# Will this change to a Trainium2 kernel pass its check?

The kernel runs 3 model parts in a row (gemma1b, dsv2, olmo1) on the 8 cores of one Trainium2 chip. It is written with Tile and Bass and kept as a source tree under src/, which a build step joins into one file. The check builds it, runs it in the instruction-level simulator with the race detector on, and compares the outputs with a reference. The source before the change passes.

## The change

~~~diff
--- a/src/common/consts.py
+++ b/src/common/consts.py
@@ -26,6 +26,8 @@
     "eps": (CONST + 7424, [128, 6], F32),
     "ones32": (CONST + 7456, [128, 1], F32),
     "weights2": (CONST + 7488, [128, 2], BF16),
+    **{f"prb{i}": (160000 + 32 * i, [16, 2], BF16) for i in range(7)},
+    "prbg": (CONST + 7520, [128, 8, 2], BF16),
     "cs1": (CONST + 5536, [128, 2, 48], BF16),
     "csq": (CONST + 5728, [128, 2, 192], BF16),
     "y0t": (CONST + 6528, [128, 9, 48], BF16),
--- a/src/common/exchange.py
+++ b/src/common/exchange.py
@@ -17,6 +17,17 @@
         self._send(i, mine, repeat=pattern)
     def scatter(self, i, mine, pattern="R p S n t -> S p R n t"):
         self._send(i, mine, rearrange=pattern)
+    def probe(self, base, mine, every):
+        tc, cc = self.tc, self.cc
+        for arm in tc.SwitchCoreId(engines=[mybir.EngineType.Pool], n=128):
+            rank = arm.logical % 8
+            if rank:
+                pid, rid, mask = _route(arm, 0)
+                cc.remote_dma(every[rank - 1][:16], mine, remote_sem=cc.sems[base + rank - 1], pid=pid, routing_id=rid, dma_engine_mask=mask)
+            else:
+                phys = [logical_to_physical_core_id(arm.logical + r, arm.node_id_4) for r in range(8)]
+                for r in range(1, 8):
+                    cc.wait_inc(cc.sems[base + r - 1], get_dma_mask_from_physical(phys[r], phys[0]).bit_count(), acquire=[every[r - 1][:16]], block_collective=True)
     def last_send(self):
         return self.cc.last_trigger
     def to_rank0(self, i, mine, place):
--- a/src/schedule.py
+++ b/src/schedule.py
@@ -92,6 +92,10 @@
     down0, down1 = g_layer.lower_loads(env, g)
     more = d_layer.attention_loads(env, d)
     stream.run(([more["w_kv"]], down0, down1, [more["w_q"]], [more["w_lift"]], more["w_o"]))
+    P = [getattr(env.c, f"prb{i}") for i in range(7)]
+    with Round(env.tc, [p[:] for p in P] + [env.c.prbg[:]]) as r:
+        r.gather(7, env.c.ones[:, 0:2], "R p t -> S p R t")
+        r.probe(0, d.wkv[:16, 0, 0:2], P)
     d_ffn.prepare(env, d.gate0, d.gate1, d.up0)
     d_keys.prepare(env, d)
     keys = d_layer.fold_kv(env, d, lambda i: range(3 * i - 12, 3 * i - 9) if i >= 4 else ())
~~~

## Review

The diff adds a method probe and a second Round before d_ffn.prepare. This look opens src/common/exchange.py, the file of the second hunk: which semaphores do gather and _send use, and how does Round start and end?

~~~text
$ cat -n src/common/exchange.py | sed -n '1,80p'
1	from concourse import mybir
2	from concourse.libnrt import get_dma_mask_from_physical, logical_to_physical_core_id, PhysicalAddress
3	CHIP = [list(range(8))]
4	class Round:
5	    def __init__(self, tc, into):
6	        self.tc, self.into = tc, into
7	    def __enter__(self):
8	        self.ctx = self.tc.collective(replica_groups=CHIP, shared_outs=self.into, sems=len(self.into))
9	        self.cc = self.ctx.__enter__()
10	        return self
11	    def __exit__(self, *exc):
12	        return self.ctx.__exit__(*exc)
13	    def _send(self, i, mine, **how):
14	        count = self.cc.remote_dma_broadcast_einops(self.into[i], mine, remote_sem=self.cc.sems[i], **how)
15	        self.cc.wait_inc(self.cc.sems[i], count, acquire=[self.into[i]])
16	    def gather(self, i, mine, pattern="R p n t -> S p R n t"):
17	        self._send(i, mine, repeat=pattern)
18	    def scatter(self, i, mine, pattern="R p S n t -> S p R n t"):
19	        self._send(i, mine, rearrange=pattern)
20	    def last_send(self):
21	        return self.cc.last_trigger
22	    def to_rank0(self, i, mine, place):
23	        tc, cc, every = self.tc, self.cc, self.into[i]
24	        for arm in tc.SwitchCoreId(engines=[mybir.EngineType.Pool], n=128):
25	            rank = arm.logical % 8
26	            if rank:
27	                pid, rid, mask = _route(arm, 0)
28	                cc.remote_dma(place(rank), mine, remote_sem=cc.sems[i], pid=pid, routing_id=rid, dma_engine_mask=mask)
29	            else:
30	                phys = [logical_to_physical_core_id(arm.logical + r, arm.node_id_4) for r in range(8)]
31	                total = sum(get_dma_mask_from_physical(p, phys[0]).bit_count() for p in phys[1:])
32	                cc.wait_inc(cc.sems[i], total, acquire=[every])
33	def _route(arm, rank):
34	    phys = logical_to_physical_core_id(arm.logical - arm.logical % 8 + rank, arm.node_id_4)
35	    to = PhysicalAddress.from_phys(phys, node_id=arm.node_id_4)
36	    return to.pnc, to.rid, get_dma_mask_from_physical(int(arm) % 128, phys)
37	def on_rank0(tc, body):
38	    for arm in tc.SwitchCoreId(engines=[mybir.EngineType.SP], n=128):
39	        if arm.logical % 8 == 0:
40	            body()
~~~

Round opens tc.collective with sems equal to len(into), 8 in the new case; to_rank0 waits on rank 0 once, on one semaphore, for the total of all senders and without block_collective, while the probe waits once for each sender on a semaphore of its own. The diff places tiles from src/common/consts.py at CONST + 7520 and at 160000. This look asks which table entries lie near those offsets.

~~~text
$ cat -n src/common/consts.py | sed -n '1,75p'
1	import math
2	from concourse import mybir
3	from src.common.arena import BF16, CONST, F32
4	ALU, ACT = mybir.AluOpType, mybir.ActivationFunctionType
5	FAR = -1e30
6	D1, D2 = math.sqrt(1152.0), math.sqrt(2048.0)
7	GAINS = {
8	    "gemma1b_g_a": (0, 9, 1.0, 1.0), "gemma1b_g_a2": (9, 9, 1.0, D1), "gemma1b_g_m": (18, 9, 1.0, D1), "gemma1b_g_m2": (27, 9, 1.0, D1),
9	    "gemma1b_g_kn": (36, 2, 0.0, 16.0), "gemma1b_g_qn": (38, 2, 0.0, 1.0),
10	    "dsv2_g_a": (40, 16, 0.0, 1.0), "dsv2_g_m": (56, 16, 0.0, D2), "dsv2_g_c": (72, 4, 0.0, math.sqrt(512.0)), "olmo1_g_a": (76, 16, 0.0, D2),
11	}
12	LATER = 40
13	ROWS = 94
14	TABLE = {
15	    "ident": (CONST, [128, 128], BF16),
16	    "ones": (CONST + 256, [128, 128], BF16),
17	    "ident32": (CONST + 512, [128, 128], F32),
18	    "turn32": (CONST + 1024, [128, 128], BF16),
19	    "turn64": (CONST + 1280, [128, 128], BF16),
20	    "gain": (CONST + 1536, [128, ROWS], F32),
21	    "mask1": (CONST + 1920, [128, 2, 384], BF16),
22	    "mask2": (CONST + 3456, [128, 2, 256], BF16),
23	    "cos2": (CONST + 4480, [128, 256], BF16),
24	    "sin2": (CONST + 4992, [128, 256], BF16),
25	    "pos": (CONST + 5504, [128, 6], F32),
26	    "eps": (CONST + 7424, [128, 6], F32),
27	    "ones32": (CONST + 7456, [128, 1], F32),
28	    "weights2": (CONST + 7488, [128, 2], BF16),
29	    "cs1": (CONST + 5536, [128, 2, 48], BF16),
30	    "csq": (CONST + 5728, [128, 2, 192], BF16),
31	    "y0t": (CONST + 6528, [128, 9, 48], BF16),
32	}
33	EPS = [1152 * 1e-6, 256 * 1e-12, 2048 * 1e-6, 512 * 1e-12, 1e-6]
34	LOG_EXP, GELU, SILU = "natural_log_exp_and_others", "gelu_apprx_tanh_and_others", "silu_and_others"
35	def gain(c, name):
36	    first, rows, _, _ = GAINS[name]
37	    return c.gain[:, first : first + rows]
~~~

The method probe runs from src/schedule.py, the file of the third hunk. This look asks what stands before and after the insertion point.

~~~text
$ cat -n src/schedule.py | sed -n '55,130p'
55	    norm, *gains = setup.first_gains(env.ins, t)
56	    for loads in ([norm], [wk0], [wk1], gains):
57	        stream.batch(*loads, queue=nc.scalar)
58	    rows = g_entry.own_rows(env.ins, g, pid), g_entry.query_rows(env.ins, g, pid)
59	    stream.run(([rows[0]], setup.own_angles(env.ins, t, pid), [wv], [rows[1]], [wq], setup.query_angles(env.ins, env.c, t, pid)))
60	    setup.identity(nc, env.lanes, env.c, t)
61	    with Round(tc, [g.kvall[:], g.ysums0[:], g.ysums1[:], g.hall0[:], g.hall1[:], g.hallc[:]]) as r:
62	        g_entry.own(env, g, t)
63	        setup.fill_gains(nc, env.lanes, env.arena, env.c, t)
64	        setup.fill_own(nc, env.lanes, env.arena, env.c, t)
65	        g_keys.run(env, g, t)
66	        r.gather(0, g.kvo[:])
67	        stream.sent(env.lanes)
68	        stream.gate()
69	        lifts = g_layer.lift_loads(env, g)
70	        stream.run(([wo], [lifts[0]], [lifts[1]]))
71	        setup.fill_queries(nc, env.lanes, env.arena, env.c, t)
72	        setup.mask(nc, env.lanes, env.c, t)
73	        g_queries.run(env, g)
74	        g_entry.residual(env, g)
75	        g_scores.run(env, g)
76	        setup.load_rest(nc, env.ins, env.c, t)
77	        g_mix.run(env, g)
78	        r.scatter(1, g.yhead0[:])
79	        r.scatter(2, g.yhead1[:])
80	        stream.sent(env.lanes)
81	        stream.gate()
82	        stream.batch(lifts[2])
83	        g_attn_out.run(env, g)
84	        r.gather(3, g.h20[:])
85	        r.gather(4, g.h21[:])
86	        stream.sent(env.lanes, [g.pause])
87	        r.gather(5, g.h2c[:])
88	        setup.fill_rest(nc, env.lanes, env.arena, env.c, t)
89	def gemma_ffn(env, g, d):
90	    stream = env.stream
91	    stream.gate()
92	    down0, down1 = g_layer.lower_loads(env, g)
93	    more = d_layer.attention_loads(env, d)
94	    stream.run(([more["w_kv"]], down0, down1, [more["w_q"]], [more["w_lift"]], more["w_o"]))
95	    d_ffn.prepare(env, d.gate0, d.gate1, d.up0)
96	    d_keys.prepare(env, d)
97	    keys = d_layer.fold_kv(env, d, lambda i: range(3 * i - 12, 3 * i - 9) if i >= 4 else ())
98	    queries = d_layer.fold_q(env, d, lambda i: (i - 2,) if 2 <= i < 8 else range(6, 9) if i == 8 else ())
99	    g_ffn.first(env, g, keys, queries)
100	def dsv2_attention(env, d, g, o):
101	    nc, tc, stream = env.nc, env.tc, env.stream
102	    lifts = d_layer.lift_loads(env, d)
103	    with Round(tc, [g.sumsa0[:], g.sumsa1[:], d.yall0[:], d.yall1[:], d.latall[:]]) as r:
104	        r.scatter(0, g.parta0[:])
105	        r.scatter(1, g.parta1[:])
106	        stream.sent(env.lanes)
107	        stream.gate()
108	        stream.batch(lifts[0])
109	        g_ffn.lift_piece(env, g, 0, 4)
110	        nc.scalar.preload_act_table_set(LOG_EXP)
111	        g_fold.run(env, g, False, d.y0a)
112	        r.gather(2, d.y0a[:, :FOLDED, :])
113	        r.gather(3, d.y0a[:, FOLDED:, :])
114	        d_latent.run(env, d)
115	        r.gather(4, d.lat[:])
116	        stream.sent(env.lanes, [g.pause])
117	        stream.gate()
118	        stream.run([load] for load in lifts[1:3])
119	        nc.scalar.preload_act_table_set(GELU)
120	        g_ffn.lift_piece(env, g, 4, 7, banks=(3, 4, 6))
121	        d_ffn.prepare(env, d.up1)
122	        d_ffn.prepare_lower(env, d)
123	        stream.batch(lifts[3])
124	        nc.scalar.preload_act_table_set(LOG_EXP)
125	        d_queries.squares(env, d)
126	        d_queries.products(env, d, 0)
127	        d_queries.products(env, d, 1)
128	        d_queries.turn(env, d)
129	        d_keys.rotary(env, d)
130	        d_keys.run(env, d)
~~~

The insertion stands after stream.run of the w_kv, down and w_q loads and before d_ffn.prepare at line 95, and it sends to tiles prbg at CONST + 7520 and prb0 to prb6 at 160000. Both come from the arena that consts.py imports at its line 3. This look asks the value of CONST, the end of the region and how allocation works.

~~~text
$ cat -n src/common/arena.py | sed -n '1,70p'
1	from types import SimpleNamespace
2	from concourse import mybir
3	BF16, F32 = mybir.dt.bfloat16, mybir.dt.float32
4	CONST, WORK, WEIGHT, END = 0, 7616, 61696, 212800
5	class Arena:
6	    def __init__(self, nc, stack):
7	        self.nc = nc
8	        self.base = -(-nc.sbuf_base // 64) * 64
9	        self.slab = stack.enter_context(nc.sbuf_tensor("arena", [128, END // 4], F32, align_bytes=64))
10	        assert nc.sbuf_base - self.base >= END, (nc.sbuf_base, self.base)
11	        self.banks = [stack.enter_context(nc.psum_tensor(f"bank{i}", [128, 512], F32)) for i in range(8)]
12	    def lay(self, prefix, table):
13	        out = {}
14	        for name, (at, shape, dtype) in table.items():
15	            size = 2 if dtype == BF16 else 4
16	            for n in shape[1:]:
17	                size *= n
18	            assert at % 32 == 0 and at + size <= END, (prefix, name, at, size)
19	            out[name] = self.nc.alloc_sbuf_tensor_at(f"{prefix}_{name}", shape, dtype, offset=self.base + at)
20	        return SimpleNamespace(**out)
21	def half(bank):
22	    return bank[:, :].bitcast(BF16)
~~~

The tile prb0 lies at 160000 and the source of the probe is d.wkv, of the dsv2 layer. This look asks, in src/dsv2/plan.py, which tiles of that layer cover 160000 to 160224; the path is taken from the d tiles of src/schedule.py and is likely the layer plan.

~~~text
$ cat -n src/dsv2/plan.py | sed -n '1,80p'
1	from src.common.arena import BF16, CONST, F32, WEIGHT as W, WORK as A
2	TABLE = {
3	    "wkv": (W + 69312, [128, 16, 576], BF16),
4	    "wq": (W + 87744, [128, 16, 384], BF16),
5	    "wqr": (W + 100032, [128, 9, 128], BF16),
6	    "lift": (W + 104128, [128, 4, 512], BF16),
7	    "wo": (W + 108224, [128, 2, 2048], BF16),
8	    "gate0": (W + 116480, [128, 5568], BF16),
9	    "gate1": (W + 127616, [128, 5568], BF16),
10	    "up0": (W, [128, 5568], BF16),
11	    "up1": (W + 11136, [128, 5568], BF16),
12	    "down0": (W + 22272, [128, 6, 1024], BF16),
13	    "down1": (W + 34560, [128, 6, 1024], BF16),
14	    "wkr": (A + 25152, [128, 9, 128], BF16),
15	    "wtmp": (A + 39712, [128, 2, 576], F32),
16	    "y0a": (CONST + 5536, [128, 9, 32], BF16),
17	    "yall0": (W + 138752, [128, 8, 5, 32], BF16),
18	    "yall1": (W + 141312, [128, 8, 4, 32], BF16),
19	    "sqall": (W + 143360, [128, 9, 256], BF16),
20	    "rsq": (A + 53952, [128, 2], F32),
21	    "xga": (A + 13280, [128, 16, 6], F32),
22	    "xgb": (A + 13664, [128, 16, 26], F32),
23	    "sq": (A + 15328, [128, 9, 32], BF16),
24	    "sqa": (A + 15328, [128, 16, 6], BF16),
25	    "sqb": (A + 15520, [128, 16, 26], BF16),
26	    "lv": (A + 13280, [128, 4, 256], BF16),
27	    "rs": (A + 17376, [128, 32], F32),
28	    "lat": (A + 17504, [128, 5, 32], BF16),
29	    "latg": (A + 17824, [128, 4, 32], F32),
30	    "lsq": (A + 18336, [128, 4, 32], BF16),
31	    "lrs": (A + 18592, [128, 32], F32),
32	    "mixa": (A + 18720, [128, 2, 48], BF16),
33	    "mixb": (A + 18912, [128, 2, 208], BF16),
34	    "latall": (A + 29920, [128, 8, 5, 32], BF16),
35	    "q": (A + 32480, [128, 3, 256], BF16),
36	    "kn": (A + 34016, [128, 2, 256], BF16),
37	    "kr": (A + 16352, [128, 2, 256], BF16),
38	    "v": (A + 36064, [128, 2, 256], BF16),
39	    "t": (A + 47008, [128, 2, 256], F32),
40	    "kt": (A + 20736, [128, 2, 256], F32),
41	    "sm": (W + 146944, [128, 4, 256], F32),
42	    "st": (A + 53888, [128, 16], F32),
43	    "p": (W + 138752, [128, 4, 256], BF16),
44	    "inv": (W + 140800, [128, 2, 256], F32),
45	    "pt": (W + 144896, [128, 2, 2, 256], BF16),
46	    "partx": (A + 37088, [128, 8, 16, 6], BF16),
47	    "part0": (A + 38624, [128, 8, 8, 26], BF16),
48	    "part1": (A + 41952, [128, 8, 8, 26], BF16),
49	    "sumsx": (A + 22848, [128, 8, 16, 6], BF16),
50	    "sums0": (A + 24384, [128, 8, 8, 26], BF16),
51	    "sums1": (A + 27712, [128, 8, 8, 26], BF16),
52	    "x1": (A + 32480, [128, 16, 32], F32),
53	    "h2a": (A + 16352, [128, 16, 6], BF16),
54	    "h2b0": (A + 16544, [128, 8, 26], BF16),
55	    "h2b1": (A + 16960, [128, 8, 26], BF16),
56	    "hall2a": (A + 3328, [128, 8, 16, 6], BF16),
57	    "hall2b0": (A + 4864, [128, 8, 8, 26], BF16),
58	    "hall2b1": (A + 8192, [128, 8, 8, 26], BF16),
59	    "ha": (A + 17504, [128, 16, 48], BF16),
60	    "hb0": (A + 37088, [128, 8, 208], BF16),
61	    "hb1": (A + 40416, [128, 8, 208], BF16),
62	    "act": (A + 34560, [128, 3, 208], F32),
63	    "hida": (A + 19744, [128, 6, 48], BF16),
64	    "hidb": (A, [128, 6, 208], BF16),
65	    "parta": (A + 23232, [128, 8, 16, 6], BF16),
66	    "sumsa": (A + 24768, [128, 8, 16, 6], BF16),
67	    "partb0": (A + 37920, [128, 8, 8, 26], BF16),
68	    "partb1": (A + 41248, [128, 8, 8, 26], BF16),
69	    "sumsb0": (A + 44576, [128, 8, 8, 26], BF16),
70	    "sumsb1": (A + 47904, [128, 8, 8, 26], BF16),
71	    "y1t": (A + 51232, [128, 16, 32], BF16),
72	    "nat0": (A + 23232, [128, 1024], BF16),
73	    "nat1": (A + 20736, [128, 1024], BF16),
74	}
~~~

WORK is 7616 and WEIGHT 61696, and lay adds the base to each offset without an overlap check. prb0 at 160000 is WEIGHT + 98304, and wq runs from WEIGHT + 87744 for 16*384*2 = 12288 bytes to WEIGHT + 100032, so prb0 to prb6 lie inside wq. prbg runs from 7520 to 7552, below WORK. Hazard one: the probe overwrites wq. This look asks where src/dsv2/queries.py, the likely reader, reads wq.

~~~text
$ cat -n src/dsv2/queries.py | sed -n '1,50p'
1	from src.common import norms
2	from src.common.consts import ACT, ALU
3	from src.dsv2.config import FOLDED, GEMMA_TILES as G, SCALE, TILES
4	ORDER = ((0, 1, 2), (2, 0, 1))
5	def products(env, m, half):
6	    nc, b = env.nc, env.banks
7	    y = (m.yall0, m.yall1)[half]
8	    with env.lanes.section("dsv2.queries", [y, m.wq, m.wqr, *b[:3]]) as s:
9	        for n in ORDER[half]:
10	            for j in range(y.shape[2]):
11	                k = FOLDED * half + j
12	                w = m.wqr[:, k, :] if n == 2 else m.wq[:, k, 192 * n : 192 * n + 128]
13	                last = nc.tensor.matmul(b[n][:, :256], w, y[:, :, j, :], start=k == 0, stop=k == G - 1)
14	        s.pe.up(last)
15	def squares(env, m):
16	    with env.lanes.section("dsv2.squares", [m.yall0, m.yall1, m.sqall]) as s:
17	        for y, tiles in ((m.yall0, slice(0, FOLDED)), (m.yall1, slice(FOLDED, G))):
18	            s.dve.up(env.nc.vector.tensor_tensor(m.sqall[:, tiles, :].rearrange("p k (c j) -> p c k j", c=8), y[:], y[:], ALU.mult))
19	def _roots(env, s, m, bank):
20	    nc, c = env.nc, env.c
21	    for q in range(2):
22	        for k in range(G):
23	            twice = k + G < TILES
24	            last = nc.tensor.matmul(bank[:, q : q + 1], m.sqall[:, k, 128 * q : 128 * q + 128], c.weights2[:, twice : twice + 1], start=k == 0, stop=k == G - 1)
25	    return s.pe.up(last)
26	def turn(env, m):
27	    nc, c, b = env.nc, env.c, env.banks
28	    uses = [m.q, m.t, m.sqall, m.rsq, c.turn32, c.cos2, c.sin2, c.weights2, c.eps, *b[:4], b[7]]
29	    with env.lanes.section("dsv2.turn", uses) as s:
30	        pe, act, dve, pool = s.pe, s.act, s.dve, s.pool
31	        wide, order = (lambda ap: ap.rearrange("p (c j) -> p c j", c=8)), (lambda ap: ap.rearrange("p (j c) -> p c j", c=8))
32	        got = act.up(nc.scalar.activation(m.q[:, 2, :], b[2][:, :256], ACT.Copy, scale=SCALE))
33	        sums = _roots(env, s, m, b[7])
34	        nc.tensor.wait_ge(act.sem, got)
35	        swapped = pe.up(nc.tensor.matmul(b[3][:, :256], c.turn32[:, :], m.q[:, 2, :], start=True, stop=True))
36	        nc.gpsimd.wait_ge(act.sem, got)
37	        with_cos = pool.up(nc.gpsimd.tensor_tensor(wide(m.t[:, 0, :]), wide(m.q[:, 2, :]), order(c.cos2[:]), ALU.mult))
38	        nc.vector.wait_ge(pe.sem, swapped)
39	        t = dve.up(nc.vector.tensor_tensor(wide(m.t[:, 1, :]), wide(b[3][:, :256]), order(c.sin2[:]), ALU.mult))
40	        for n in (0, 1):
41	            act.up(nc.scalar.activation(m.q[:, n, :], b[n][:, :256], ACT.Copy, scale=SCALE))
42	        root = norms.root(nc, s, m.rsq[:], b[7][:, 0:2], c.eps[:, 4:5], (pe, sums), scale=1.0 / 2048)
43	        nc.vector.wait_ge(dve.sem, t)
44	        nc.vector.wait_ge(pool.sem, with_cos)
45	        dve.up(nc.vector.tensor_tensor(m.q[:, 2, :], m.t[:, 0, :], m.t[:, 1, :], ALU.add))
46	        s.free(act, root, m.rsq)
~~~

The diff adds writes of the prb tiles inside wq, after the line 94 load of src/schedule.py. This look asks for lines in src that name d.wq or w_q, with fold_q. The other hazards still open are the semaphore indices and block_collective.

~~~text
$ grep -rnE 'd\.wq\b|w_q\b|d\.wqr|def fold_q|d\.wkv|block_collective|to_rank0|def own_rows' src
src/olmo1/layer.py:9:        "qkv": [(m.wq, rows("w_q")), (m.wk, rows("w_k")), (m.wv, rows("w_v"))],
src/main.py:8:        "gemma1b_w_q": (None, heads), "gemma1b_w_o": (heads, None),
src/main.py:10:        "dsv2_w_q": columns, "dsv2_w_lift": columns, "dsv2_w_o": rows,
src/main.py:12:        "olmo1_w_q": columns, "olmo1_w_k": columns, "olmo1_w_v": columns, "olmo1_w_o": columns,
src/gemma1b/layer.py:7:    return (m.wk0, k[:, :EARLY, :]), (m.wk1, k[:, EARLY:, :]), (m.wq, runs("w_q")), (m.wv, runs("w_v")), (m.wo, rows(env, "w_o"))
src/gemma1b/entry.py:6:def own_rows(ins, m, pid):
src/schedule.py:94:    stream.run(([more["w_kv"]], down0, down1, [more["w_q"]], [more["w_lift"]], more["w_o"]))
src/schedule.py:178:        r.to_rank0(6, g.nat[:48, :], g_output.place(y0))
src/schedule.py:207:        r.to_rank0(7, d.nat0[:32, :], g_output.place(y1[0]))
src/schedule.py:211:        r.to_rank0(8, d.nat1[:32, :], g_output.place(y1[1]))
src/schedule.py:213:        r.to_rank0(9, o.y[:48, :], o_output.place(o.rows))
src/common/exchange.py:22:    def to_rank0(self, i, mine, place):
src/dsv2/layer.py:7:    loads = {name: (w, rows(env, name)) for w, name in ((m.wkv, "w_kv"), (m.wq, "w_q"), (m.lift, "w_lift"))}
src/dsv2/layer.py:30:def fold_q(env, m, tiles):
~~~

Of the hazards, the wait with block_collective and the blocking order on the Pool engine still stand open, because the probe in the diff passes block_collective=True where to_rank0 passes nothing. This look asks where lib defines wait_inc.

~~~text
$ grep -rnE 'block_collective|def wait_inc|def collective\b' lib/concourse
(library or docs, not printed)
~~~

products reads wq at columns 192*n to 192*n+128 for k below G, and src/dsv2/layer.py line 7 pairs wq with w_q. prb0 sits at byte 98304 - 87744 = 10560 of wq, row 13 of 768 bytes. This look asks whether fold_kv and fold_q read row 13 and from what columns.

~~~text
$ cat -n src/dsv2/layer.py | sed -n '1,60p'
1	from src.common.consts import ACT, ALU, gain
2	from src.common.stream import pieces
3	from src.dsv2.config import GEMMA_TILES as G, TILES
4	def rows(env, name):
5	    return env.ins["dsv2_" + name].rearrange("(k p) n -> p k n", p=128)
6	def attention_loads(env, m):
7	    loads = {name: (w, rows(env, name)) for w, name in ((m.wkv, "w_kv"), (m.wq, "w_q"), (m.lift, "w_lift"))}
8	    loads["w_o"] = pieces(m.wo, rows(env, "w_o"), (1,))
9	    return loads
10	def _fold(nc, s, m, c, w, k, freed, parts):
11	    g = lambda k: gain(c, "dsv2_g_a")[:, k : k + 1]
12	    if k + G < TILES:
13	        term = m.wtmp[:, k % 2, : w.shape[2]]
14	        if k - 2 in freed:
15	            nc.scalar.wait_ge(s.dve.sem, freed[k - 2])
16	        nc.vector.wait_ge(s.act.sem, s.act.up(nc.scalar.activation(term, w[:, k + G, :], ACT.Copy, scale=g(k + G))))
17	    for to, columns in parts:
18	        if k + G < TILES:
19	            ins = nc.vector.scalar_tensor_tensor(to, columns(w[:, k, :]), g(k), columns(term), ALU.mult, ALU.add)
20	        else:
21	            ins = nc.vector.tensor_scalar(to, columns(w[:, k, :]), g(k), None, ALU.mult)
22	        freed[k] = s.dve.up(ins)
23	def fold_kv(env, m, tiles):
24	    freed = {}
25	    def work(s, i):
26	        for k in tiles(i):
27	            rotary = m.wkr[:, k, :].rearrange("p (r e) -> p r e", r=2), lambda ap: ap[:, 512:576].unsqueeze(1).to_broadcast([128, 2, 64])
28	            _fold(env.nc, s, m, env.c, m.wkv, k, freed, [(m.wkv[:, k, :512], lambda ap: ap[:, :512]), rotary])
29	    return (m.wkv, m.wkr, m.wtmp, env.c.gain), work
30	def fold_q(env, m, tiles):
31	    freed = {}
32	    heads = lambda ap: ap.rearrange("p (h e) -> p h e", h=2)
33	    def work(s, i):
34	        for k in tiles(i):
35	            rotary = heads(m.wqr[:, k, :]), lambda ap: heads(ap)[:, :, 128:192]
36	            _fold(env.nc, s, m, env.c, m.wq, k, freed, [(heads(m.wq[:, k, :])[:, :, :128], lambda ap: heads(ap)[:, :, :128]), rotary])
37	    return (m.wq, m.wqr, m.wtmp, env.c.gain), work
38	def lift_loads(env, m):
39	    out = []
40	    for name, tensors in (("w_gate", (m.gate0, m.gate1)), ("w_up", (m.up0, m.up1))):
41	        for i, t in enumerate(tensors):
42	            out.append((t, rows(env, name)[:, 8 * i : 8 * i + 8, :], t[:, : 8 * 684].rearrange("p (k n) -> p k n", k=8)))
43	    return out
44	def lower_loads(env, m):
45	    out = []
46	    for i, t in enumerate((m.down0, m.down1)):
47	        down = env.ins["dsv2_w_down"][:, 1024 * i : 1024 * i + 1024]
48	        out.append([(t, down[:640, :].rearrange("(k p) n -> p k n", p=128), t[:, :5, :]), (t, down[640:, :], t[:44, 5, :])])
49	    return out
~~~

The grep in lib pointed to lib/concourse/tile.py, lines 607 to 806, for wait_inc and block_collective, and to lib/concourse/open_sends.py line 656. This look asks what the blocking wait does on Pool and whether it holds later sends.

~~~text
$ cat -n lib/concourse/tile.py | sed -n '727,806p'
(library or docs, not printed)
~~~

fold_q reads row k + 9 of wq whole, so row 13 goes into k = 4 and row 14 into k = 5. prb0 to prb5 lie from column 288 to 369 of row 13, prb6 at row 14, column 0. A wait with block_collective executes on Pool and holds later sends, signals and waits of its own collective. This look asks whether lib refuses or reports a read whose bytes another tensor has since overwritten.

~~~text
$ grep -rnE '(stale|clobber|overwritten|another tensor|other tensor|last written (by|through)|different tensor).*(read|tensor|raise|buffer)|class \w*(Stale|Clobber|Owner)\w*' lib/concourse
(library or docs, not printed)
~~~

The grep pointed to lib/concourse/bass_interp_rust.pyi, lines 461 to 462: by default a read of bytes last written through another tensor raises. The order of the wq load and the probe remains open. src/dsv2/layer.py line 2 imports src.common.stream; this look asks whether stream.run issues the wq load at once or keeps it for after the probe.

~~~text
$ cat -n src/common/stream.py | sed -n '1,60p'
1	class Stream:
2	    DEPTH = 8
3	    def __init__(self, tc):
4	        self.tc, self.turn = tc, 0
5	        self.sems = [tc.alloc_semaphore(f"stream{i}") for i in range(self.DEPTH)]
6	        self.left, self.ticks, self.need = tc.alloc_semaphore("left"), 0, 0
7	    def sent(self, lanes, pause=()):
8	        with lanes.section("sent", list(pause[:1])) as s:
9	            s.pool.up(self.tc.nc.gpsimd.nop())
10	            for t in pause:
11	                self.tc.nc.gpsimd.wait_ge(s.pool.sem, s.pool.n)
12	                s.pool.up(self.tc.nc.gpsimd.memset(t[:], 0.0))
13	            self.tc.nc.gpsimd.nop().then_inc(self.left, 1)
14	        self.ticks += 1
15	    def gate(self):
16	        self.need = self.ticks
17	    def batch(self, *loads, queue=None):
18	        queue = queue or self.tc.nc.sync
19	        sem = self.sems[self.turn % self.DEPTH]
20	        loads = list(loads)
21	        tensors = list({id(load[0]): load[0] for load in loads}.values())
22	        with self.tc.tile_critical(name=f"load{self.turn}", done={(sem, 16 * len(loads)): [t[:] for t in tensors]}):
23	            if self.need:
24	                queue.wait_ge(self.left, self.need)
25	                self.need = 0
26	            for tensor, source, *dst in loads:
27	                queue.dma_start(dst[0] if dst else tensor[:], source).then_inc(sem, 16)
28	        self.turn += 1
29	    def run(self, batches):
30	        for loads in batches:
31	            self.batch(*loads)
32	def pieces(tensor, source, cuts, dst=None):
33	    dst = tensor[:] if dst is None else dst
34	    edges = [0, *cuts, source.shape[1]]
35	    return [(tensor, source[:, a:z, :], dst[:, a:z, :]) for a, z in zip(edges, edges[1:])]
~~~

The stream.py lines answered the order question: run calls batch, which writes out each dma_start within its call, so in program order the wq load precedes the probe. The bytes overlap: wq covers WEIGHT + 87744 to WEIGHT + 100032, and prb0 starts at WEIGHT + 98304. The check now has to show whether the read of wq in fold_q raises.

## Verdict

1. The change adds a Round before d_ffn.prepare: a gather into prbg and sends from ranks 1 to 7 into prb0 to prb6 of rank 0.
2. prbg occupies 7520 to 7552; weights2 ends at 7492 and WORK starts at 7616, so it is free in the printed tables.
3. prb0 lies at 160000 = WEIGHT 61696 + 98304. wq starts at WEIGHT + 87744 and has 16 * 384 * 2 = 12288 bytes, so it ends at WEIGHT + 100032. Arena.lay checks alignment and END, not overlap. prb0 begins at byte 10560 of wq: row 13 (13 * 768 = 9984), column 288. prb6 begins at byte 10752, row 14, column 0.
4. Before, nothing in this step wrote wq between its load at schedule.py line 94 and fold_q. stream.batch writes out that load within its call, so in program order the probe follows it.
5. fold_q follows at line 98. _fold reads w[:, k + G, :] whole; G is likely 9 (nine rows of wqr), so k = 4 reads row 13 and k = 5 row 14. An ordering wait does not restore the weights. The interpreter's stub says that a read of another tensor's bytes raises by default.
6. Semaphores: slots 0 to 6 each have one sender, slot 7 the gather. The blocking Pool wait counts sends that likely need nothing held behind it. open_sends.py line 656 was not opened, so a refusal stays open but weighs less.
7. The risk that weighs most is the read of wq on rank 0: bad read.

Forecast: bad read.

## The check

~~~text
tile_stack_gemma1b_dsv2_olmo1.py: 48 modules, 1997 lines
E   concourse.bass_interp.WorkerFailure: Worker process crashed during simulation: 1 (exit code 1)
E   Worker 1 raised RuntimeError: Attempt to read data for sbuf tensor timed_kernel/dsv2_wq_185 (id: 98) accessed memory that's potentially conflicting with
E     - timed_kernel/const_prb0_108 (debug: Some(OpDebugInfo(OpDebugInfoData { op_name: None, tensorizer_id: None, filename: Some("tile_stack_gemma1b_dsv2_olmo1.py"), lineno: Some(22), bass_funcname: Some("common_arena__Arena.lay"), kernel_name: Some("test_tile_stack_gemma1b_dsv2_olmo1:timed_kernel"), 
E     - timed_kernel/const_prb1_109 (debug: Some(OpDebugInfo(OpDebugInfoData { op_name: None, tensorizer_id: None, filename: Some("tile_stack_gemma1b_dsv2_olmo1.py"), lineno: Some(22), bass_funcname: Some("common_arena__Arena.lay"), kernel_name: Some("test_tile_stack_gemma1b_dsv2_olmo1:timed_kernel"), 
E     - timed_kernel/const_prb2_110 (debug: Some(OpDebugInfo(OpDebugInfoData { op_name: None, tensorizer_id: None, filename: Some("tile_stack_gemma1b_dsv2_olmo1.py"), lineno: Some(22), bass_funcname: Some("common_arena__Arena.lay"), kernel_name: Some("test_tile_stack_gemma1b_dsv2_olmo1:timed_kernel"), 
E     - timed_kernel/const_prb3_111 (debug: Some(OpDebugInfo(OpDebugInfoData { op_name: None, tensorizer_id: None, filename: Some("tile_stack_gemma1b_dsv2_olmo1.py"), lineno: Some(22), bass_funcname: Some("common_arena__Arena.lay"), kernel_name: Some("test_tile_stack_gemma1b_dsv2_olmo1:timed_kernel"), 
E     - timed_kernel/const_prb4_112 (debug: Some(OpDebugInfo(OpDebugInfoData { op_name: None, tensorizer_id: None, filename: Some("tile_stack_gemma1b_dsv2_olmo1.py"), lineno: Some(22), bass_funcname: Some("common_arena__Arena.lay"), kernel_name: Some("test_tile_stack_gemma1b_dsv2_olmo1:timed_kernel"), 
E     - timed_kernel/const_prb5_113 (debug: Some(OpDebugInfo(OpDebugInfoData { op_name: None, tensorizer_id: None, filename: Some("tile_stack_gemma1b_dsv2_olmo1.py"), lineno: Some(22), bass_funcname: Some("common_arena__Arena.lay"), kernel_name: Some("test_tile_stack_gemma1b_dsv2_olmo1:timed_kernel"), 
E    [len(self.mem_ids) = 216]
E   caused by RuntimeError: in instruction I-1397: OpDebugInfo(OpDebugInfoData { op_name: None, tensorizer_id: None, filename: Some("tile_stack_gemma1b_dsv2_olmo1.py"), lineno: Some(89), bass_funcname: Some("common_order__Engine.__getattr__.<locals>.call"), kernel_name: Some("test_tile_stack_gemma1b_dsv2_olmo1:timed_kernel"), 
1 failed
~~~

## Finding the cause

The message names dsv2_wq, read while its bytes belong to const_prb0 to const_prb5, and this agrees with the offsets read before. The cure is a place for prb0 to prb6 that holds no live tensor. This look asks, for the gemma1b plan first, which entries use WEIGHT offsets from 138000 up or CONST bytes.

~~~text
$ grep -rnE '^ +.*\((W|WEIGHT|CONST|A|WORK)\b.*(BF16|F32)\)|import .*(WEIGHT|CONST)' src/gemma1b
src/gemma1b/plan.py:1:from src.common.arena import BF16, CONST, F32, WEIGHT as W, WORK as A
src/gemma1b/plan.py:3:    "wk0": (W, [128, 4, 256], BF16),
src/gemma1b/plan.py:4:    "wk1": (W + 2048, [128, 5, 256], BF16),
src/gemma1b/plan.py:5:    "wv": (W + 4608, [128, 9, 256], BF16),
src/gemma1b/plan.py:6:    "wq": (W + 9216, [128, 9, 256], BF16),
src/gemma1b/plan.py:7:    "wo": (W + 13824, [128, 2, 1152], BF16),
src/gemma1b/plan.py:8:    "gate": (W + 22080, [128, 9, 864], BF16),
src/gemma1b/plan.py:9:    "up0": (W + 37632, [128, 4, 864], BF16),
src/gemma1b/plan.py:10:    "up1": (W + 44544, [128, 5, 864], BF16),
src/gemma1b/plan.py:11:    "down0": (W + 53184, [128, 7, 640], BF16),
src/gemma1b/plan.py:12:    "down1": (W + 62144, [128, 7, 512], BF16),
src/gemma1b/plan.py:13:    "xo": (A, [128, 1152], BF16),
src/gemma1b/plan.py:14:    "xt": (A + 2304, [128, 9, 48], F32),
src/gemma1b/plan.py:15:    "sq": (A + 4032, [128, 9, 48], BF16),
src/gemma1b/plan.py:16:    "xg": (A + 4896, [128, 9, 48], F32),
src/gemma1b/plan.py:17:    "rs": (A + 49600, [128, 48], F32),
src/gemma1b/plan.py:18:    "kprod": (A + 6624, [128, 4, 48], F32),
src/gemma1b/plan.py:19:    "ksq": (A + 7392, [128, 2, 48], BF16),
src/gemma1b/plan.py:20:    "krs": (A + 7584, [128, 48], F32),
src/gemma1b/plan.py:21:    "kvo": (A + 7776, [128, 4, 48], BF16),
src/gemma1b/plan.py:22:    "kvall": (A + 8160, [128, 8, 4, 48], BF16),
src/gemma1b/plan.py:23:    "xgo": (A + 11232, [128, 9, 48], BF16),
src/gemma1b/plan.py:24:    "xq": (W + 69312, [128, 2, 1152], BF16),
src/gemma1b/plan.py:25:    "sqq": (W + 73920, [128, 9, 192], BF16),
src/gemma1b/plan.py:26:    "xgq": (A + 20544, [128, 9, 192], BF16),
src/gemma1b/plan.py:27:    "vt": (A + 47008, [128, 2, 384], BF16),
src/gemma1b/plan.py:28:    "v": (A + 43168, [128, 3, 256], BF16),
src/gemma1b/plan.py:29:    "qprod": (A + 15168, [128, 4, 192], F32),
src/gemma1b/plan.py:30:    "qsq": (A + 18240, [128, 2, 192], BF16),
src/gemma1b/plan.py:31:    "rq": (A + 19008, [128, 2], F32),
src/gemma1b/plan.py:32:    "rs2": (A + 19072, [128, 48], F32),
src/gemma1b/plan.py:33:    "pause": (W + 79744, [128, 1024], BF16),
src/gemma1b/plan.py:34:    "qt": (A + 19776, [128, 2, 192], BF16),
src/gemma1b/plan.py:35:    "sm": (A + 20544, [128, 2, 384], F32),
src/gemma1b/plan.py:36:    "p": (A + 23616, [128, 2, 384], BF16),
src/gemma1b/plan.py:37:    "inv": (A + 25152, [128, 192], F32),
src/gemma1b/plan.py:38:    "qraw": (A + 25920, [128, 2, 192], F32),
src/gemma1b/plan.py:39:    "kraw": (A + 27456, [128, 2, 48], F32),
src/gemma1b/plan.py:40:    "pt": (A + 28224, [128, 3, 192], BF16),
src/gemma1b/plan.py:41:    "st": (A + 29376, [128, 16], F32),
(66 lines in all)
~~~

The gemma1b look covers one layer. This look asks the same of src/olmo1, the third model part: which offsets do its entries use, and from which bytes of CONST and WEIGHT?

~~~text
$ grep -rnE 'CONST|W \+|\(W,|WEIGHT' src/olmo1
src/olmo1/plan.py:1:from src.common.arena import BF16, F32, WEIGHT as W, WORK as A
src/olmo1/plan.py:3:    **{f"k{i}": (W + 71424 + 6144 * i, [128, 24, 128], BF16) for i in range(4)},
src/olmo1/plan.py:4:    "v": (W + 46848, [128, 96, 128], BF16),
src/olmo1/plan.py:5:    "wq": (W + 96000, [128, 16, 256], BF16),
src/olmo1/plan.py:6:    "wk": (W + 104192, [128, 16, 256], BF16),
src/olmo1/plan.py:7:    "wv": (W + 138752, [128, 16, 256], BF16),
src/olmo1/plan.py:8:    "wo0": (W + 112384, [128, 8, 256], BF16),
src/olmo1/plan.py:9:    "wo1": (W + 146944, [128, 8, 256], BF16),
~~~

The layer plans may not hold every placement. This look asks which other lines under src/common and beside it place tensors by CONST, WEIGHT or END, or call lay, so that a free place can be judged.

~~~text
$ grep -rnE 'CONST|WEIGHT|\bEND\b|\.lay\(|alloc_sbuf_tensor|sbuf_tensor\(' src
src/olmo1/plan.py:1:from src.common.arena import BF16, F32, WEIGHT as W, WORK as A
src/gemma1b/plan.py:1:from src.common.arena import BF16, CONST, F32, WEIGHT as W, WORK as A
src/gemma1b/plan.py:52:    "x1b": (CONST + 1920, [128, 9, 16], F32),
src/schedule.py:39:    g = env.arena.lay("gemma", g_plan.TABLE)
src/schedule.py:40:    d = env.arena.lay("dsv2", d_plan.TABLE)
src/schedule.py:41:    o = env.arena.lay("olmo", o_plan.TABLE)
src/common/arena.py:4:CONST, WORK, WEIGHT, END = 0, 7616, 61696, 212800
src/common/arena.py:9:        self.slab = stack.enter_context(nc.sbuf_tensor("arena", [128, END // 4], F32, align_bytes=64))
src/common/arena.py:10:        assert nc.sbuf_base - self.base >= END, (nc.sbuf_base, self.base)
src/common/arena.py:18:            assert at % 32 == 0 and at + size <= END, (prefix, name, at, size)
src/common/arena.py:19:            out[name] = self.nc.alloc_sbuf_tensor_at(f"{prefix}_{name}", shape, dtype, offset=self.base + at)
src/common/setup.py:3:from src.common.arena import BF16, F32, WEIGHT, half
src/common/setup.py:7:AT = WEIGHT + 138752
src/common/setup.py:24:    t = arena.lay("setup", TEMPS)
src/common/consts.py:3:from src.common.arena import BF16, CONST, F32
src/common/consts.py:15:    "ident": (CONST, [128, 128], BF16),
src/common/consts.py:16:    "ones": (CONST + 256, [128, 128], BF16),
src/common/consts.py:17:    "ident32": (CONST + 512, [128, 128], F32),
src/common/consts.py:18:    "turn32": (CONST + 1024, [128, 128], BF16),
src/common/consts.py:19:    "turn64": (CONST + 1280, [128, 128], BF16),
src/common/consts.py:20:    "gain": (CONST + 1536, [128, ROWS], F32),
src/common/consts.py:21:    "mask1": (CONST + 1920, [128, 2, 384], BF16),
src/common/consts.py:22:    "mask2": (CONST + 3456, [128, 2, 256], BF16),
src/common/consts.py:23:    "cos2": (CONST + 4480, [128, 256], BF16),
src/common/consts.py:24:    "sin2": (CONST + 4992, [128, 256], BF16),
src/common/consts.py:25:    "pos": (CONST + 5504, [128, 6], F32),
src/common/consts.py:26:    "eps": (CONST + 7424, [128, 6], F32),
src/common/consts.py:27:    "ones32": (CONST + 7456, [128, 1], F32),
src/common/consts.py:28:    "weights2": (CONST + 7488, [128, 2], BF16),
src/common/consts.py:30:    "prbg": (CONST + 7520, [128, 8, 2], BF16),
src/common/consts.py:31:    "cs1": (CONST + 5536, [128, 2, 48], BF16),
src/common/consts.py:32:    "csq": (CONST + 5728, [128, 2, 192], BF16),
src/common/consts.py:33:    "y0t": (CONST + 6528, [128, 9, 48], BF16),
src/common/env.py:11:        self.c = self.arena.lay("const", consts.TABLE)
src/dsv2/plan.py:1:from src.common.arena import BF16, CONST, F32, WEIGHT as W, WORK as A
src/dsv2/plan.py:16:    "y0a": (CONST + 5536, [128, 9, 32], BF16),
~~~

CONST offers few free places of 32 bytes, and olmo1 wo1 and dsv2 sm reach up to WEIGHT + 151040. The diff runs the probe after fill_rest of the first Round. This look asks what the temporaries of setup at WEIGHT + 138752 cover.

~~~text
$ cat -n src/common/setup.py | sed -n '1,50p'
1	import numpy as np
2	from concourse import bass, mybir
3	from src.common.arena import BF16, F32, WEIGHT, half
4	from src.common.consts import ALU, FAR, GAINS, LATER, ROWS
5	from src.common import tables
6	I32 = mybir.dt.int32
7	AT = WEIGHT + 138752
8	TEMPS = {
9	    "grow": (AT, [128, 128], BF16),
10	    "norm": (AT + 11520, [128, 9], BF16),
11	    "norm32": (AT + 11552, [128, 9], F32),
12	    "key1": (AT + 256, [128, 8, 48], I32),
13	    "diag": (AT + 1792, [128, 128], I32),
14	    "late": (AT + 8448, [128, 2, 384], BF16),
15	    "own": (AT + 3328, [128, 2, 128], BF16),
16	    "query": (AT + 7424, [128, 2, 2, 128], BF16),
17	    "turns": (AT + 3840, [128, 256], F32),
18	    "grow2": (AT + 4864, [128, 128], BF16),
19	    "key2": (AT + 5120, [128, 8, 32], I32),
20	    "cs2": (AT + 6144, [128, 2, 2, 32], BF16),
21	    "cs2r": (AT + 6400, [128, 2, 2, 4, 32], BF16),
22	}
23	def place(nc, arena):
24	    t = arena.lay("setup", TEMPS)
25	    t.tables = nc.inline_tensor(np.concatenate([tables.quarter_turn(32), tables.quarter_turn(64)], axis=1), "tables32")
26	    t.where = nc.inline_tensor(tables.positions(), "positions32")
27	    return t
28	def identity(nc, lanes, c, t):
29	    with lanes.section("setup.ident", [c.ident, c.ident32, t.diag, t.key1]) as s:
30	        nc.vector.wait_ge(s.pool.sem, s.pool.up(nc.gpsimd.iota(t.diag[:], [[1, 128]], base=0, channel_multiplier=-1)))
31	        s.dve.up(nc.vector.tensor_scalar(c.ident[:], t.diag[:], 0.0, None, ALU.is_equal))
32	        s.dve.up(nc.vector.tensor_scalar(c.ident32[:], t.diag[:], 0.0, None, ALU.is_equal))
33	        s.pool.up(nc.gpsimd.iota(t.key1[:], [[1, 8], [8, 48]], base=0, channel_multiplier=0))
34	def first_gains(ins, t):
35	    yield t.norm, ins["gemma1b_g_a"].rearrange("(p k) -> p k", k=9)
36	    for name, (first, rows, _, _) in GAINS.items():
37	        if 0 < first < LATER:
38	            yield t.grow, ins[name].rearrange("(r d) -> r d", d=128), t.grow[first - 9 : first - 9 + rows, :]
39	def own_angles(ins, t, pid):
40	    for i, name in enumerate(("cos", "sin")):
41	        mine = ins["gemma1b_" + name].rearrange("(j c) d -> c j d", c=8)[bass.ds(pid, 1), :, :]
42	        yield t.own, mine.rearrange("o j d -> (o j) d"), t.own[:48, i, :]
43	def query_angles(ins, c, t, pid):
44	    for i, name in enumerate(("cos", "sin")):
45	        tiles = ins["gemma1b_" + name].rearrange("(s k p) d -> s p k d", s=2, p=96)
46	        yield t.query, tiles[bass.ds(pid % 2, 1), :, :, :].rearrange("o p k d -> (o p) k d"), t.query[:96, i, :, :]
47	    yield c.pos, t.where[:, bass.ds(pid * 4 + 2, 4)], c.pos[:, 2:6]
48	def load_rest(nc, ins, c, t):
49	    nc.sync.dma_start(t.turns[:], t.tables[:, :])
50	    nc.sync.dma_start(c.pos[:, 0:2], t.where[:, 0:2])
~~~

The grep of the gemma1b plan stopped at line 41 of its tables. This look reads the rest of src/gemma1b/plan.py and asks whether any of its tiles reaches WEIGHT + 150016, where a place for the seven small tiles may be.

~~~text
$ cat -n src/gemma1b/plan.py | sed -n '41,75p'
41	    "st": (A + 29376, [128, 16], F32),
42	    "mix": (A + 29440, [128, 2, 192], BF16),
43	    "yhead0": (A + 15168, [128, 8, 5, 24], BF16),
44	    "yhead1": (A + 17088, [128, 8, 4, 24], BF16),
45	    "ysums0": (A + 49792, [128, 8, 5, 24], BF16),
46	    "ysums1": (A + 51712, [128, 8, 4, 24], BF16),
47	    "t": (A + 30208, [128, 9, 48], F32),
48	    "h20": (A + 31936, [128, 5, 32], BF16),
49	    "h21": (A + 32256, [128, 4, 32], BF16),
50	    "h2c": (A + 32512, [128, 9, 16], BF16),
51	    "x1": (A + 45280, [128, 9, 32], F32),
52	    "x1b": (CONST + 1920, [128, 9, 16], F32),
53	    "hall0": (A + 32800, [128, 8, 5, 32], BF16),
54	    "hall1": (A + 35360, [128, 8, 4, 32], BF16),
55	    "hallc": (A + 37408, [128, 8, 9, 16], BF16),
56	    "act": (A, [128, 3, 256], F32),
57	    "hida": (A + 3072, [128, 7, 256], BF16),
58	    "hidb": (A + 52096, [128, 7, 128], BF16),
59	    "parta0": (A + 6912, [128, 8, 5, 32], BF16),
60	    "parta1": (A + 9472, [128, 8, 4, 32], BF16),
61	    "partb": (A, [128, 8, 9, 16], BF16),
62	    "sumsa0": (A + 20544, [128, 8, 5, 32], BF16),
63	    "sumsa1": (A + 23104, [128, 8, 4, 32], BF16),
64	    "sumsb": (A + 49792, [128, 8, 9, 16], BF16),
65	    "fold": (A + 11520, [128, 9, 32], F32),
66	    "fsq": (A + 12672, [128, 9, 32], BF16),
67	    "nat": (A + 20736, [128, 1152], BF16),
68	}
~~~

dsv2 sm, at WEIGHT + 146944, and olmo1 wo1, at the same offset, cover the candidate place. This look asks where src writes them, so that it can be judged whether both come later than the Round of the probe at line 96 of src/schedule.py.

~~~text
$ grep -rnE '\.sm\b|wo1|fill_rest|load_rest|prb' src
src/olmo1/output.py:6:    with lanes.section("olmo.project", [m.mixall, m.wo0, m.wo1, m.res, m.yt, m.y, c.ident, b[6], b[7]]) as s:
src/olmo1/output.py:10:                    w = (m.wo0, m.wo1)[r // 4][:, 2 * (r % 4) + h, 128 * n : 128 * n + 128]
src/olmo1/layer.py:11:        "wo": [(m.wo0, wo[:, 0:8, :]), (m.wo1, wo[:, 8:16, :])],
src/olmo1/plan.py:9:    "wo1": (W + 146944, [128, 8, 256], BF16),
src/gemma1b/scores.py:6:    uses = [m.qt, m.rq, m.kvall, m.vt, m.v, m.sm, m.p, m.pt, m.st, c.mask1, c.ident, *b[:5]]
src/gemma1b/scores.py:20:        groups = [(b[g][:ROWS, :384], c.mask1[:ROWS, g, :], m.sm[:ROWS, g, :], m.p[:ROWS, g, :], m.st[:ROWS, 4 * g : 4 * g + 4], ready[g]) for g in range(2)]
src/schedule.py:76:        setup.load_rest(nc, env.ins, env.c, t)
src/schedule.py:88:        setup.fill_rest(nc, env.lanes, env.arena, env.c, t)
src/schedule.py:95:    P = [getattr(env.c, f"prb{i}") for i in range(7)]
src/schedule.py:96:    with Round(env.tc, [p[:] for p in P] + [env.c.prbg[:]]) as r:
src/common/setup.py:48:def load_rest(nc, ins, c, t):
src/common/setup.py:96:def fill_rest(nc, lanes, arena, c, t):
src/common/consts.py:29:    **{f"prb{i}": (160000 + 32 * i, [16, 2], BF16) for i in range(7)},
src/common/consts.py:30:    "prbg": (CONST + 7520, [128, 8, 2], BF16),
src/dsv2/scores.py:5:    with lanes.section("dsv2.scores", [m.q, m.rsq, m.kn, m.kr, m.sm, m.p, m.pt, m.st, m.v, c.mask2, c.ident, *b[:6]]) as s:
src/dsv2/scores.py:12:            groups.append((b[i][:, :256], c.mask2[:, i % 2, :], m.sm[:, i, :], m.p[:, i, :], m.st[:, 4 * i : 4 * i + 4], full))
~~~

Among the setup temporaries the printed norm begins at WEIGHT + 138752 + 11520 = WEIGHT + 150272, and late ends at WEIGHT + 138752 + 9984 = WEIGHT + 148736. Seven places from WEIGHT + 150016 to WEIGHT + 150240 lie between them. Does the kernel pass with prb0 to prb6 there?

The message names a read of dsv2_wq whose bytes conflict with const_prb0 to const_prb5. Line 29 of src/common/consts.py, which the change added, places prb0 to prb6 from 160000, which is WEIGHT 61696 + 98304. Line 4 of src/dsv2/plan.py places wq from WEIGHT + 87744 for 12288 bytes, so up to WEIGHT + 100032. Line 94 of src/schedule.py loads wq, then probe writes the seven small tiles on rank 0: prb0 to prb5 in row 13 of wq and prb6 in row 14. Line 16 of src/dsv2/layer.py then reads row k + 9 whole for fold_q, so k = 4 meets row 13, last written through other tensors. That worker 1 is core 0, rank 0, agrees with it.

~~~diff
--- a/src/common/consts.py
+++ b/src/common/consts.py
@@ -26,7 +26,7 @@
     "eps": (CONST + 7424, [128, 6], F32),
     "ones32": (CONST + 7456, [128, 1], F32),
     "weights2": (CONST + 7488, [128, 2], BF16),
-    **{f"prb{i}": (160000 + 32 * i, [16, 2], BF16) for i in range(7)},
+    **{f"prb{i}": (211712 + 32 * i, [16, 2], BF16) for i in range(7)},
     "prbg": (CONST + 7520, [128, 8, 2], BF16),
     "cs1": (CONST + 5536, [128, 2, 48], BF16),
     "csq": (CONST + 5728, [128, 2, 192], BF16),
~~~

The check likely passes: 211712 is WEIGHT + 150016, and the printed tables put dsv2 sm and olmo1 wo1 there; both are likely written after the probe. The remaining risk is an unopened rule for sends in lib/concourse/open_sends.py.

~~~text
tile_stack_gemma1b_dsv2_olmo1.py: 48 modules, 1997 lines
Relative error of output 0 in the simulator: 5.159e-03
Relative error of output 1 in the simulator: 6.776e-03
Relative error of output 2 in the simulator: 7.658e-03
1 passed
~~~

## Why

In src/common/consts.py the change places prb0 to prb6 from offset 160000, which is WEIGHT 61696 + 98304. In src/dsv2/plan.py wq covers WEIGHT + 87744 to WEIGHT + 100032, so the seven tiles lie in its rows 13 and 14. In src/schedule.py the wq load at line 94 comes ahead of the probe, and fold_q follows; _fold in src/dsv2/layer.py reads row k + G whole. The failed run names a read of dsv2_wq conflicting with const_prb0 to const_prb5. Moving the seven tiles to 211712, and nothing else, made the check pass, which isolates their placement as the cause. In these runs, receive tiles laid over loaded weights that were still to be read failed, and the same tiles held at an offset where dsv2 sm and olmo1 wo1 also lie, so sharing bytes was not by itself the fault.

Read before the verdict: src/common/exchange.py:1-80, src/common/consts.py:1-75, src/schedule.py:55-130, src/common/arena.py:1-70, src/dsv2/plan.py:1-80, src/dsv2/queries.py:1-50, src/dsv2/layer.py:1-60, lib/concourse/tile.py:727-806, src/common/stream.py:1-60.
